# Will this change to a Trainium2 kernel pass its check?

The kernel runs 3 model parts in a row (tinyllama, hgrn, minicpm2) on the 8 cores of one Trainium2 chip. It is written with Tile and Bass and kept as a source tree under src/, which a build step joins into one file. The check builds it, runs it in the instruction-level simulator with the race detector on, and compares the outputs with a reference. The source before the change passes.

## The change

~~~diff
--- a/src/hgrn/output.py
+++ b/src/hgrn/output.py
@@ -18,24 +18,24 @@
     if i == 2:
         cx.stream.free("wo2", m)
     return bank, m
+def residual(cx, s, i):
+    nc, p = cx.nc, s.p
+    cx.hold_pool(s.y0[i], p.b_o_in)
+    s.res[i] = cx.pool.tick(nc.gpsimd.tensor_tensor(p.res[:, i, :], p.y0[i][:, 0:OWN], p.b_o[:], ALU.add))
+    cx.hold_pool(*cx.exchange.ends(f"y0t{i}"))
+    s.clear[i] = cx.pool.tick(nc.gpsimd.memset(p.x1m[i][64:128, T : 2 * T], 0.0))
 def finish(cx, s, i):
     nc, p = cx.nc, s.p
-    cx.hold_pool(s.y0[i], p.b_o_in, *s.flow_free)
-    res = cx.pool.tick(nc.gpsimd.tensor_tensor(p.res[:, i, :], p.y0[i][:, 0:OWN], p.b_o[:], ALU.add))
-    if i == 0:
-        for t in range(3):
-            cx.hold_pool(*s.msg_free)
-            s.x1m_clear = cx.pool.tick(nc.gpsimd.memset(p.x1m[t][64:128, T : 2 * T], 0.0))
     bank, m = _columns(cx, s, i)
     xb = p.xb[i % 2]
-    cx.hold(nc.vector, m, res, s.x1_turned.get(i - 2))
+    cx.hold(nc.vector, m, s.res[i], s.flow_free, s.x1_turned.get(i - 2))
     b = cx.dve.tick(nc.vector.tensor_tensor(xb[:], bank.f[:, 0:OWN], p.res[:, i, :], ALU.add))
     s.x1[i] = cx.dve.tick(nc.vector.tensor_tensor(p.x1[:, i, :], bank.f[:, 0:OWN], p.res[:, i, :], ALU.add))
     cx.arena.wide.give(bank, s.x1[i])
     yield
-    cx.hold(nc.scalar, *s.msg_free)
+    cx.hold(nc.scalar, s.clear[i])
     end = turn_out(cx, xb, OWN, p.x1m[i], s.vectors.col("h_g_m", 2), b)
     s.x1_turned[i] = cx.pe.now()
     stat = squares(cx, p.junk[:, 0:OWN], p.x1[:, i, :], p.x1m[i][:].bitcast(F32)[:, 128:129], s.x1[i])
-    s.x1all[i] = cx.exchange.gather(f"x1_2{i}", p.x1all[i][:], p.x1m[i][:], end, stat, s.x1m_clear)
+    s.x1all[i] = cx.exchange.gather(f"x1_2{i}", p.x1all[i][:], p.x1m[i][:], end, stat, s.clear[i])
 
--- a/src/hgrn/plan.py
+++ b/src/hgrn/plan.py
@@ -19,9 +19,8 @@
     p.xb = [tile("early", f"xb2_{i}", [128, 192]) for i in range(2)]
     arena.reuse("early", 17920)
     p.x1m = [tile("early", f"x1m2_{i}", [128, 258]) for i in three]
-    arena.reuse("flow")
-    p.x1 = tile("flow", "x1_2", [128, 3, 192], F32)
-    p.res = tile("flow", "res2", [128, 3, 192], F32)
-    p.y1 = [tile("flow", f"y1_{i}", [128, 192]) for i in three]
+    p.x1 = tile("flow", "x1_2", [128, 3, 192], F32, at=0)
+    p.res = tile("flow", "res2", [128, 3, 192], F32, at=7776)
+    p.y1 = [tile("flow", f"y1_{i}", [128, 192], at=4608 + 384 * i) for i in three]
     return p
 
--- a/src/minicpm2/weights.py
+++ b/src/minicpm2/weights.py
@@ -8,15 +8,15 @@
     qkv = []
     for n, lo, w in (("w_q", 0, OWN), ("w_k", OWN, E), ("w_v", OWN + E, E)):
         qkv += paired(ins[n], lo, w, OWN)
-    calm = lambda name, shape, pieces, step: Load(name, shape, cut(pieces, step), calm=True)
+    small = lambda name, shape, pieces, step: Load(name, shape, cut(pieces, step))
     down = [(lambda t: t[:].rearrange("p (c j) n -> p c (j n)", j=FF_BLOCKS), ins["w_down"].rearrange("(c p j) n -> p c (j n)", p=FF_ROWS, j=FF_BLOCKS))]
     return [
         Load("k3", [128, N, BLOCKS * E], cache("k_past")),
         Load("wqkv3", [128, 12, QKV], qkv),
         Load("v3", [128, N, BLOCKS * E], cache("v_past")),
-        calm("wo3", [64, 8 * GROUPS, OWN], plain(ins["w_o"], p=64), 12),
-        calm("wgu3", [128, 12, 2 * FF], paired(ins["w_gate"], 0, FF, OWN) + paired(ins["w_up"], FF, FF, OWN), 2),
-        calm("wd3", [FF_ROWS, 32, OWN], down, 4),
+        small("wo3", [64, 8 * GROUPS, OWN], plain(ins["w_o"], p=64), 12),
+        small("wgu3", [128, 12, 2 * FF], paired(ins["w_gate"], 0, FF, OWN) + paired(ins["w_up"], FF, FF, OWN), 2),
+        small("wd3", [FF_ROWS, 32, OWN], down, 4),
     ]
 def vectors(ins):
     return [("m_" + n, ins[n]) for n in ("g_a", "g_m")]
--- a/src/schedule.py
+++ b/src/schedule.py
@@ -73,13 +73,16 @@
     keep_warm(cx, 2, "wo")
     step(attends[1])
     t.own.turn()
-    keep_warm(cx, 2, "wo")
+    keep_warm(cx, 4, "wo")
     step(attends[2])
-    run(attends[1], outputs[1])
-    step(x1s[0])
-    step(attends[2], attends[2])
+    run(attends[1])
+    keep_warm(cx, 3, "wo")
+    run(outputs[1])
+    keep_warm(cx, 3, "wo")
+    step(x1s[0], attends[2])
+    keep_warm(cx, 3, "wo")
     run(x1s[0], attends[2], outputs[2])
-    keep_warm(cx, 4, "wo")
+    keep_warm(cx, 4, "w_gate")
     step(x1s[1])
     t_in.join_columns(cx, t)
     weave(ins[0], x1s[1], pause(2), x1s[2])
@@ -92,9 +95,8 @@
     m_weights.shape_rotary(cx, m.p)
     run(ins[2])
     run(outs[0])
-    run(outs[1])
-    weave(outs[2], pause(1), t.ends[0])
-    run(t.ends[1])
+    run(outs[1], outs[2])
+    run(*t.ends[:2])
 def keep_warm(cx, count, name="w_q"):
     w, here = cx.stream.get(name)
     warm(cx, count, w[:].rearrange("p k n -> p (k n)")[:, 0:512], here)
@@ -103,12 +105,15 @@
     h.glu_done, h.trail_free = t.glu_done, [t.down[2]]
     h_gates.join_columns(cx, h)
     gates, h.x1s = ([f(cx, h, i) for i in three] for f in (h_gates.gates, h_output.finish))
+    h_output.residual(cx, h, 0)
+    h_output.residual(cx, h, 1)
     keep_warm(cx, 6, "yuf")
     run(gates[0])
     h_output.send(cx, h, 0)
     step(t.ends[2])
     weave(gates[1], pause(2), t.ends[2])
-    h.msg_free, h.flow_free = cx.exchange.ends("y0"), [t.y0[2]]
+    h.flow_free = t.y0[2]
+    h_output.residual(cx, h, 2)
     h_output.send(cx, h, 1)
     keep_warm(cx, 6, "yuf")
     step(h.x1s[0])
@@ -118,10 +123,11 @@
 def recurrence_feed_forward(cx, t, h):
     ins = [h_in.ffn_in(cx, h, i) for i in range(3)]
     out = lambda i, slot, *before: h_out.ffn_out(cx, h, i, slot, *cx.exchange.ends(*before))
-    weave(ins[0], pause(1), h.x1s[1], pause(6), h.x1s[2])
+    weave(ins[0], pause(1), h.x1s[1])
     run(out(0, 0, "part"))
     t_out.send_rows(cx, t)
-    run(ins[1])
+    step(h.x1s[2])
+    weave(ins[1], h.x1s[2])
     run(out(1, 1, "part"))
     run(ins[2])
     run(out(2, 0, "half0"))
--- a/src/states.py
+++ b/src/states.py
@@ -14,13 +14,13 @@
     t.own = Vectors(cx, "own_g", ["g", "g+"], t_weights.own_pieces(cx, ti), cx.nc.gpsimd, step=2, shuffle=t_output.own_order)
     t.gains = Vectors(cx, "gains", range(16), t_weights.gain_pieces(ti), cx.nc.scalar, step=16, area="parts", at=0)
     t.mixed, t.x1all, t.y0T, h.mixed, h.x1all, h.parts = {}, {}, {}, {}, {}, {}
-    cx.stream = Stream(cx, order_of_loads(cx, t, h, ti, hi, mi))
+    cx.stream = Stream(cx, order_of_loads(cx, t, h, m, ti, hi, mi))
     t.p = t_plan.plan(cx)
     h.p = h_plan.plan(cx, t.p)
     m.p = m_plan.plan(cx, h.p)
     for s, names in (
         (t, "x_read r hT projected turned v qkT p_read pT_read attended mixT x1 x1_turned hid parts down y0 rows"),
-        (h, "prepared s x1 x1_turned hid y1"),
+        (h, "prepared s res clear x1 x1_turned hid y1"),
     ):
         for n in names.split():
             setattr(s, n, {})
@@ -28,10 +28,10 @@
     h.y0T, h.y0, h.trailed, h.done, h.gate_free = t.y0T, t.y0, [None, None], [None, None], [None, None]
     m.keys, h.rows = {}, []
     return t, h, m
-def order_of_loads(cx, t, h, ti, hi, mi):
-    sent = lambda name: Gate(lambda: next(iter(cx.exchange.ends(name)), None))
+def order_of_loads(cx, t, h, m, ti, hi, mi):
+    gate = lambda marks, i: Gate(lambda: marks.get(i))
     first, down = (lambda v: (v[:-3], v[-3:]))(t_weights.loads(cx, ti))
     hgrn, minicpm2 = h_weights.loads(hi), m_weights.loads(mi)
-    gate = lambda marks, i: Gate(lambda: marks.get(i))
-    return [*first, gate(t.x1all, 1), *hgrn[:2], *down, *hgrn[2:4], gate(h.x1all, 0), hgrn[4], gate(h.x1all, 2), *minicpm2]
+    entered = Gate(lambda: getattr(m, "xall", None))
+    return [*first, gate(t.x1all, 0), *hgrn[:2], *down, *hgrn[2:], gate(h.x1all, 1), *minicpm2[:3], entered, *minicpm2[3:]]
 
~~~

## Review

The diff moves gates between the loads in src/states.py, drops calm from three loads in src/minicpm2/weights.py and adds a gate. This look, taken from the Stream call in src/states.py, asks how src/common/stream.py treats Gate, calm and order.

~~~text
$ cat -n src/common/stream.py | sed -n '1,80p'
1	from src.common.order import Mark
2	class Load:
3	    def __init__(self, name, shape, pieces, calm=False):
4	        self.name, self.shape, self.pieces, self.calm = name, shape, pieces, calm
5	        self.after, self.freed, self.mark, self.tile = [], None, None, None
6	    def bytes(self):
7	        n = 2
8	        for x in self.shape[1:]:
9	            n *= x
10	        return -(-n // 32) * 32
11	class Pad:
12	    def __init__(self, size):
13	        self.size = size
14	class Gate:
15	    def __init__(self, mark):
16	        self.mark = mark
17	class Stream:
18	    SEMS = 14
19	    def __init__(self, cx, loads):
20	        self.cx, self.queue = cx, [x for x in loads if not isinstance(x, Pad)]
21	        self.loads = {x.name: x for x in loads if isinstance(x, Load)}
22	        self.sems = [cx.tc.alloc_semaphore(f"stream{k}") for k in range(self.SEMS)]
23	        self.calm_sems = [cx.tc.alloc_semaphore(f"calm{k}") for k in range(2)]
24	        self.counts, self.sent = {}, 0
25	        size = cx.arena.end["ring"] - cx.arena.start["ring"]
26	        head, live = 0, []
27	        for x in loads:
28	            if isinstance(x, Pad):
29	                head += x.size
30	            if not isinstance(x, Load):
31	                continue
32	            if head + x.bytes() > size:
33	                head = 0
34	            lo, hi = head, head + x.bytes()
35	            x.after = [y for a, b, y in live if a < hi and lo < b]
36	            left = [(a, min(b, lo), y) for a, b, y in live if a < lo] + [(max(a, hi), b, y) for a, b, y in live if b > hi]
37	            live = left + [(lo, hi, x)]
38	            x.tile = cx.arena.tile("ring", x.name, x.shape, at=lo)
39	            head = hi
40	    def advance(self):
41	        cx, nc = self.cx, self.cx.nc
42	        while self.queue and self._may_go(self.queue[0]):
43	            x = self.queue.pop(0)
44	            if isinstance(x, Gate):
45	                cx.hold(nc.sync, x.mark())
46	                continue
47	            if callable(x):
48	                x()
49	                continue
50	            if not x.pieces:
51	                x.mark = [m for y in x.after for m in y.freed]
52	                continue
53	            for y in x.after:
54	                cx.hold(nc.sync, *y.freed)
55	            if x.calm:
56	                for n, piece in enumerate(x.pieces):
57	                    x.mark = [x.mark[-1] if n else None, self._send(x, [piece], self.calm_sems[n % 2])]
58	            else:
59	                self.sent += 1
60	                x.mark = self._send(x, x.pieces, self.sems[self.sent % self.SEMS])
61	    def _send(self, x, pieces, sem):
62	        sp, count = self.cx.nc.sync, self.counts.get(sem.name, 0)
63	        if count:
64	            self.cx.hold(sp, Mark(sem, count))
65	        for part, source in pieces:
66	            source = source(sp) if callable(source) else source
67	            sp.dma_start(out=part(x.tile), in_=source).then_inc(sem, 16)
68	            count += 16
69	        self.counts[sem.name] = count
70	        return Mark(sem, count)
71	    def _may_go(self, x):
72	        return x.mark() is not None if isinstance(x, Gate) else callable(x) or all(y.freed is not None for y in x.after)
73	    def get(self, name):
74	        self.advance()
75	        x = self.loads[name]
76	        assert x.mark is not None, f"{name} has not been sent for"
77	        return x.tile, x.mark
78	    def free(self, name, *marks):
79	        self.loads[name].freed = marks
80	        self.advance()
~~~

The printed lines show a Gate holds nc.sync, calm sends the pieces one by one on two semaphores in turn and makes the mark a list, and ring placement follows list order. From t_weights.loads in the src/states.py hunk: which loads, pads and callables of the first stage does the slice of the last three split, and what area do the gains use?

~~~text
$ cat -n src/tinyllama/weights.py | sed -n '1,60p'
1	from concourse import bass
2	from src.common.order import Mark
3	from src.common.rows import plain
4	from src.common.stream import Load, Pad
5	from src.common.types import ALU
6	from src.tinyllama.config import D, FF, HALF, KEYS, NEXT, NEXT_D, OWN, QUERY, REST, STEP, T, TILES, WHOLE
7	def loads(cx, ins):
8	    x = [Load(f"x{i}", [128, D], [(lambda t: t[:], ins["x"][T * i : T * i + T, :])]) for i in range(TILES)]
9	    view = lambda n: ins[n].rearrange("(p j) n -> p (j n)", j=STEP)
10	    qkv = [Load(n, [128, 16, w], [(lambda t: t[:].rearrange("p j n -> p (j n)"), view(n))]) for n, w in (("w_q", QUERY), ("w_k", KEYS), ("w_v", KEYS))]
11	    gu = [Load(n, [128, 16, FF], _rows_of_x1(ins[n])) for n in ("w_gate", "w_up")]
12	    down = ins["w_down"][0 : 128 * WHOLE, :].rearrange("(k p) n -> p k n", p=128)
13	    wd = [Load(f"wd{j}", [128, 2, D], [(lambda t: t[:], down[:, 2 * j : 2 * j + 2, :])]) for j in range(2)]
14	    wd.append(Load("wd2", [128, 2, D], [(lambda t: t[:, 0, :], down[:, 4, :]), (lambda t: t[0:HALF, 1, :], ins["w_down"][128 * WHOLE : FF, :])]))
15	    return [
16	        x[0],
17	        *qkv,
18	        *x[1:],
19	        Load("wo", [128, 2, D], plain(ins["w_o"])),
20	        Pad(6144),
21	        *gu,
22	        Load("gu_half", [128, 16, 2 * HALF], []),
23	        *wd,
24	    ]
25	def _rows_of_x1(w):
26	    own, rest = w[0:NEXT_D, :].rearrange("(c r) n -> r c n", r=NEXT), w[NEXT_D:, :].rearrange("(c r) n -> r c n", r=REST)
27	    tiles = lambda t: t[:].rearrange("p (c h) n -> p c h n", h=2)
28	    return [(lambda t: tiles(t)[:, :, 0], own[0:128]), (lambda t: tiles(t)[0:128:2, :, 1], own[128:NEXT]), (lambda t: tiles(t)[1:128:2, :, 1], rest)]
29	def gain_pieces(ins):
30	    return [(0, slice(0, D), ins["g_a"][:])]
31	def own_pieces(cx, ins):
32	    g = ins["g_m"]
33	    return [
34	        (0, slice(0, NEXT), lambda e: g[bass.ds(cx.pid(e) * NEXT, NEXT)]),
35	        (0, slice(NEXT, OWN), lambda e: g[bass.ds(cx.pid(e) * REST + NEXT_D, REST)]),
36	    ]
37	def own_columns(cx, p):
38	    pool, sem = cx.nc.gpsimd, cx.tc.alloc_semaphore("xown_in")
39	    x, pid = cx.inputs("tinyllama")["x"].rearrange("(i p) n -> p i n", p=T), cx.pid(cx.nc.gpsimd)
40	    pool.dma_start(out=p.xown[:, :, 0:NEXT], in_=x[:, :, bass.ds(pid * NEXT, NEXT)]).then_inc(sem, 16)
41	    pool.dma_start(out=p.xown[:, :, NEXT:OWN], in_=x[:, :, bass.ds(pid * REST + NEXT_D, REST)]).then_inc(sem, 16)
42	    p.xown_in = Mark(sem, 32)
43	def rotary(cx, p, tiles):
44	    ins, sem = cx.inputs("tinyllama"), cx.tc.alloc_semaphore(f"rotary{tiles.start}_in")
45	    for j, n in enumerate(("cos", "sin")):
46	        src = ins[n].rearrange("(i p) e -> p i e", p=128)[:, tiles]
47	        cx.nc.scalar.dma_start(out=p.cs[:, tiles, j, :], in_=src).then_inc(sem, 16)
48	    p.cs_in[tiles.start] = Mark(sem, 32)
49	def shape_rotary(cx, p, tiles):
50	    dve = cx.nc.vector
51	    cx.hold(dve, p.cs_in[tiles.start])
52	    for h in range(2):
53	        half = slice(32 * h, 32 * h + 32)
54	        cx.dve.tick(dve.tensor_copy(p.cos[:, tiles, half], p.cs[:, tiles, 0, :]))
55	        end = cx.dve.tick(dve.tensor_scalar(p.sin[:, tiles, half], p.cs[:, tiles, 1, :], (-1.0, 1.0)[h], None, ALU.mult))
56	    p.ready.update({i: end for i in range(tiles.start, tiles.stop)})
~~~

Taken from the src/schedule.py hunks, and printed beside the weights: in what order do the generators run before and after the changed lines, and where does each load get its consumer?

~~~text
$ cat -n src/schedule.py | sed -n '30,109p'
30	            cx.exchange.finish()
31	            arrived(cx, [m.p.y2all], [m.y2all])
32	        cx.nc.sync.dma_start(out=outs[2][:, :], in_=flat(m.p.y2all))
33	def prompt(cx, t, h, m):
34	    three = range(3)
35	    projects, attends, outputs, x1s, ins, outs, t.ends = ([f(cx, t, i) for i in three] for f in (t_project.project, t_attend.attend, t_output.output, t_output.finish, t_in.ffn_in, t_out.ffn_out, t_out.finish))
36	    entries = [t_entry.entry(cx, t, i) for i in three]
37	    cx.stream.advance()
38	    t.vectors.clear()
39	    cx.consts.identity(t.gains.load, lambda: t_weights.rotary(cx, t.p, slice(0, 1)), cx.consts.load_mask)
40	    t.gains.turn()
41	    run(entries[0])
42	    t_weights.rotary(cx, t.p, slice(1, 3))
43	    cx.consts.load_own()
44	    cx.exchange.open()
45	    t.own.load()
46	    t_weights.own_columns(cx, t.p)
47	    x, here = cx.stream.get("x0")
48	    warm(cx, 8, x[:, 0:512], here)
49	    cx.stream.free("x0", *t.x_read[0], cx.pe.now())
50	    t_weights.shape_rotary(cx, t.p, slice(0, 1))
51	    step(projects[0], projects[0])
52	    cx.consts.shape_mask()
53	    keep_warm(cx, 9)
54	    run(projects[0])
55	    keep_warm(cx, 3)
56	    step(attends[0], entries[1], entries[1], attends[0])
57	    t_weights.shape_rotary(cx, t.p, slice(1, 3))
58	    keep_warm(cx, 2)
59	    step(projects[1], attends[0])
60	    run(entries[1])
61	    cx.stream.free("x1", *t.x_read[1])
62	    step(projects[1])
63	    run(attends[0])
64	    step(entries[2])
65	    keep_warm(cx, 3)
66	    run(outputs[0], projects[1])
67	    step(entries[2], projects[2], attends[1])
68	    run(entries[2])
69	    cx.stream.free("x2", *t.x_read[2])
70	    step(projects[2], attends[1])
71	    keep_warm(cx, 7, "wo")
72	    run(projects[2])
73	    keep_warm(cx, 2, "wo")
74	    step(attends[1])
75	    t.own.turn()
76	    keep_warm(cx, 2, "wo")
77	    step(attends[2])
78	    run(attends[1], outputs[1])
79	    step(x1s[0])
80	    step(attends[2], attends[2])
81	    run(x1s[0], attends[2], outputs[2])
82	    keep_warm(cx, 4, "wo")
83	    step(x1s[1])
84	    t_in.join_columns(cx, t)
85	    weave(ins[0], x1s[1], pause(2), x1s[2])
86	    t.vectors.load(t.vectors.cleared)
87	    h_weights.bias(cx, h.p)
88	    m_weights.rotary(cx, m.p)
89	    run(ins[1])
90	    t.vectors.turn()
91	    h_weights.forget_bias(cx, h)
92	    m_weights.shape_rotary(cx, m.p)
93	    run(ins[2])
94	    run(outs[0])
95	    run(outs[1])
96	    weave(outs[2], pause(1), t.ends[0])
97	    run(t.ends[1])
98	def keep_warm(cx, count, name="w_q"):
99	    w, here = cx.stream.get(name)
100	    warm(cx, count, w[:].rearrange("p k n -> p (k n)")[:, 0:512], here)
101	def recurrence(cx, t, h):
102	    three = range(3)
103	    h.glu_done, h.trail_free = t.glu_done, [t.down[2]]
104	    h_gates.join_columns(cx, h)
105	    gates, h.x1s = ([f(cx, h, i) for i in three] for f in (h_gates.gates, h_output.finish))
106	    keep_warm(cx, 6, "yuf")
107	    run(gates[0])
108	    h_output.send(cx, h, 0)
109	    step(t.ends[2])
~~~

The weights lines show w_gate and w_up in three pieces each and wd0 to wd2 as the last three; gains lie in area parts as src/states.py sets. From outputs and x1s in the schedule hunk: when is wo freed, what banks are taken, and which loop awaits the new warm-up calls?

~~~text
$ cat -n src/tinyllama/output.py | sed -n '1,75p'
1	from src.common.norm import squares
2	from src.common.pipes import turn_out
3	from src.common.reduce import add_parts, groups_of, send_partial
4	from src.common.types import ALU, F32
5	from src.tinyllama.config import NEXT, REST, T
6	def output(cx, s, i):
7	    p = s.p
8	    w, here = cx.stream.get("wo")
9	    lhs = [p.mixT[i][:, 128 * k : 128 * k + 128] for k in range(2)]
10	    s.mixed[i] = yield from send_partial(cx, f"mix{i}", p.stage[i % 2], p.mixed[i], groups_of(NEXT, REST), lhs, [w[:, k, :] for k in range(2)], here, s.mixT[i], *cx.exchange.ends(f"mix{i - 2}"))
11	    if i == 2:
12	        cx.stream.free("wo", cx.pe.now())
13	def blocks(t, j):
14	    return t[:, 128 * j : 128 * j + 128].rearrange("p (h r) -> p r h", h=2) if j else t[:, 0:128]
15	def own_order(stage, loaded):
16	    out = stage.rearrange("g (r j) -> g j r", j=2)
17	    return [(out[:, 0], loaded[:, 0:128]), (out[:, 1].rearrange("g (r h) -> g r h", h=2), blocks(loaded, 1))]
18	def finish(cx, s, i):
19	    nc, p = cx.nc, s.p
20	    bank, m = add_parts(cx, p.mixed[i], slice(0, T), s.mixed[i])
21	    cx.hold(nc.vector, m, p.xown_in, s.x1_turned.get(i - 2))
22	    xb = p.xb[i % 2]
23	    for j in range(2):
24	        out = xb[:, 128 * j : 128 * j + 128]
25	        out = out.rearrange("p (r h) -> p r h", h=2) if j else out
26	        b = cx.dve.tick(nc.vector.tensor_tensor(out, blocks(bank.f, j), blocks(p.xown[:, i, :], j), ALU.add))
27	    s.x1[i] = cx.dve.tick(nc.vector.tensor_tensor(p.x1[:, i, :], bank.f[:, 0:256], p.xown[:, i, :], ALU.add))
28	    cx.arena.wide.give(bank, s.x1[i])
29	    yield
30	    end = turn_out(cx, xb, 256, p.x1m[i], s.own.cols[:], b, s.own.ready)
31	    s.x1_turned[i] = cx.pe.now()
32	    stat = squares(cx, p.junk[:], p.x1[:, i, :], p.x1m[i][:].bitcast(F32)[:, 128:129], s.x1[i])
33	    s.x1all[i] = cx.exchange.gather(f"x1{i}", p.x1all[i][:], p.x1m[i][:], end, stat)
~~~

The lines show wo is freed at line 12 only when i is 2, after the added warm-ups, while warm-up and free of wo follow the schedule. From at=0, at=4608 and at=7776 in the plan hunk: where do flow tiles lie in every plan, how large is flow, and what does reuse do?

~~~text
$ grep -rnE '"flow"|def reuse|def tile|flow_free|\bxall\b|msg_free|x1m_clear|y0t|ARENA|"early"' src
src/main.py:5:def tile_stack_tinyllama_hgrn_minicpm2_kernel(tc, ins, outs):
src/minicpm2/output.py:18:    s.x1all = cx.exchange.gather("x13", p.xall[1][:], p.xm[1][:], end, stat)
src/minicpm2/project.py:12:    x = p.xall[0]
src/minicpm2/project.py:13:    joined = join_halves(cx, x[:], N, N, s.xall)
src/minicpm2/project.py:14:    r = gathered_root(cx, p.cols[0:N, 0:3], x[:], 8, D, N, s.xall)
src/minicpm2/project.py:17:    m = cx.pe.tick(chain(cx, bank.f[0:N, 0:QKV], [(t, w[:, k, :]) for k, t in enumerate(operand(x))], {0: [*free, here, s.xall], 8: [joined]}))
src/minicpm2/plan.py:10:    p.xall = [tile("entry", f"xall3_{i}", [128, 8, 50], at=800 * i) for i in range(2)]
src/minicpm2/plan.py:14:    arena.reuse("early", 13312)
src/minicpm2/plan.py:15:    p.xm = [tile("early", f"xm3_{i}", [128, 50]) for i in range(2)]
src/minicpm2/plan.py:16:    p.res = tile("early", "res3", [N, OWN], F32)
src/minicpm2/plan.py:17:    p.x1 = tile("early", "x1_3", [N, OWN], F32)
src/minicpm2/plan.py:18:    p.xb = tile("early", "xb3", [N, OWN])
src/minicpm2/plan.py:19:    p.mix = tile("early", "mix3", [64, GROUPS, PAIRS, 2])
src/minicpm2/plan.py:20:    p.hT = tile("early", "hT3", [120, 4 * N])
src/minicpm2/plan.py:21:    p.y2 = tile("early", "y2", [N, OWN])
src/minicpm2/ffn.py:11:    x = p.xall[1]
src/minicpm2/entry.py:24:    s.xall = cx.exchange.gather("x3", p.xall[0][:], p.xm[0][:], end, stat)
src/schedule.py:111:    h.msg_free, h.flow_free = cx.exchange.ends("y0"), [t.y0[2]]
src/schedule.py:140:    h_out.send_rows(cx, h, (0, 1), m.xall)
src/common/arena.py:5:    "early": 20128,
src/common/arena.py:6:    "flow": 10368,
src/common/arena.py:40:    def tile(self, area, name, shape, dtype=BF16, at=None):
src/common/arena.py:47:    def reuse(self, area, at=0):
src/tinyllama/ffn_out.py:28:    s.y0T[i] = cx.exchange.gather(f"y0t{i}", s.next.y0T[i][:], p.y0m[i][:], out, stat)
src/tinyllama/plan.py:10:    p.junk = tile("early", "junk", [128, 256], F32)
src/tinyllama/plan.py:11:    p.hT = [tile("early", f"hT{i}", [128, 16, 128]) for i in three]
src/tinyllama/plan.py:12:    p.qkT = tile("early", "qkT", [128, 3, 384])
src/tinyllama/plan.py:13:    p.v = tile("early", "v", [128, 3, 64])
src/tinyllama/plan.py:14:    p.first, p.second = (tile("early", n, [128, 5, 64], F32) for n in ("first", "second"))
src/tinyllama/plan.py:15:    p.rot = [tile("early", f"rot{i}", [128, 6, 64]) for i in range(2)]
src/tinyllama/plan.py:16:    cx.arena.reuse("early", 1024)
src/tinyllama/plan.py:17:    p.glu = [tile("early", f"glu{i}", [128, 512], F32) for i in three]
src/tinyllama/plan.py:18:    p.row = [tile("early", f"row{i}", [128, 128], F32) for i in three]
src/tinyllama/plan.py:19:    cx.arena.reuse("early", 13312)
src/tinyllama/plan.py:20:    p.hid = [tile("early", f"hid{i}", [128, 768]) for i in three]
src/tinyllama/plan.py:21:    p.y0m = [tile("early", f"y0m{i}", [128, 258]) for i in three]
src/tinyllama/plan.py:22:    p.mixT = [tile("flow", f"mixT{i}", [128, 256]) for i in three]
src/tinyllama/plan.py:23:    p.x1 = tile("flow", "x1", [128, 3, 256], F32)
src/tinyllama/plan.py:24:    p.x1m = [tile("flow", f"x1m{i}", [128, 258]) for i in three]
src/tinyllama/plan.py:25:    p.y0 = [tile("flow", f"y0_{i}", [128, 256]) for i in three]
(57 lines in all)
~~~

The listing shows flow is 10368 bytes, tinyllama's flow tiles in order mixT, x1, x1m, y0, and y0t issued at src/tinyllama/ffn_out.py line 28; seventeen of its lines were cut off, so tile rounding stays open. From those tiles: what do src/hgrn/plan.py and the rest of the hgrn folder place and hold?

~~~text
$ grep -rnE 'tile\(|reuse|\.res\b|x1m|b_o|\.x1\b|\.free\(|stream.get|flow_free|msg_free|\.y1\b|ends\(|Load\(|return \[' src/hgrn
src/hgrn/ffn_out.py:6:    w, here = cx.stream.get("h_wd")
src/hgrn/ffn_out.py:13:    cx.hold(nc.vector, m, s.x1[i])
src/hgrn/ffn_out.py:14:    s.y1[i] = cx.dve.tick(nc.vector.tensor_tensor(p.y1[i][:], bank.f[:, 0:OWN], p.x1[:, i, :], ALU.add))
src/hgrn/ffn_out.py:15:    cx.arena.wide.give(bank, s.y1[i])
src/hgrn/ffn_out.py:17:    pairs = [(s.p.parts[i][:].rearrange("p c n -> p (c n)"), s.p.y1[i][:]) for i in tiles]
src/hgrn/ffn_out.py:18:    s.rows.append(cx.exchange.to_first(f"y1r{tiles[0]}", pairs, *(s.y1[i] for i in tiles), *after))
src/hgrn/gates.py:7:    w, here = cx.stream.get("yuf")
src/hgrn/gates.py:8:    half, room = cx.stream.get("yu_half")
src/hgrn/gates.py:19:    w, here = cx.stream.get("yuf")
src/hgrn/gates.py:20:    half, _ = cx.stream.get("yu_half")
src/hgrn/gates.py:40:        cx.stream.free("yuf", m)
src/hgrn/gates.py:41:        cx.stream.free("yu_half", m)
src/hgrn/config.py:6:    return [every[:, k, 0:T] for k in range(8)] + [every[:, 2 * k, T : 2 * T] for k in range(4)]
src/hgrn/output.py:9:    w, here = cx.stream.get("wo2")
src/hgrn/output.py:19:        cx.stream.free("wo2", m)
src/hgrn/output.py:23:    cx.hold_pool(s.y0[i], p.b_o_in, *s.flow_free)
src/hgrn/output.py:24:    res = cx.pool.tick(nc.gpsimd.tensor_tensor(p.res[:, i, :], p.y0[i][:, 0:OWN], p.b_o[:], ALU.add))
src/hgrn/output.py:27:            cx.hold_pool(*s.msg_free)
src/hgrn/output.py:28:            s.x1m_clear = cx.pool.tick(nc.gpsimd.memset(p.x1m[t][64:128, T : 2 * T], 0.0))
src/hgrn/output.py:32:    b = cx.dve.tick(nc.vector.tensor_tensor(xb[:], bank.f[:, 0:OWN], p.res[:, i, :], ALU.add))
src/hgrn/output.py:33:    s.x1[i] = cx.dve.tick(nc.vector.tensor_tensor(p.x1[:, i, :], bank.f[:, 0:OWN], p.res[:, i, :], ALU.add))
src/hgrn/output.py:34:    cx.arena.wide.give(bank, s.x1[i])
src/hgrn/output.py:36:    cx.hold(nc.scalar, *s.msg_free)
src/hgrn/output.py:37:    end = turn_out(cx, xb, OWN, p.x1m[i], s.vectors.col("h_g_m", 2), b)
src/hgrn/output.py:39:    stat = squares(cx, p.junk[:, 0:OWN], p.x1[:, i, :], p.x1m[i][:].bitcast(F32)[:, 128:129], s.x1[i])
src/hgrn/output.py:40:    s.x1all[i] = cx.exchange.gather(f"x1_2{i}", p.x1all[i][:], p.x1m[i][:], end, stat, s.x1m_clear)
src/hgrn/plan.py:6:    p.b_f, p.b_o = tile("const", "b_f2", [128, 2], F32), tile("const", "b_o2", [128, 192])
src/hgrn/plan.py:7:    p.cols = tile("const", "cols2", [128, 16], F32)
src/hgrn/plan.py:8:    p.y0T = [tile("entry", f"y0T{i}", [128, 8, 258], at=4128 * i) for i in three]
src/hgrn/plan.py:9:    p.mixed = [tile("parts", f"mixed2_{i}", [128, 8, 192], at=4096 * i) for i in three]
src/hgrn/plan.py:10:    p.x1all = [tile("entry", f"x1all2_{i}", [128, 8, 258], at=4128 * i) for i in three]
src/hgrn/plan.py:11:    p.parts = [tile("parts", f"parts2_{i}", [128, 8, 192], at=4096 * i) for i in three]
src/hgrn/plan.py:12:    p.gate = tile("work", "gate_a", [128, 3, 128], F32, at=8192), tile("work", "gate_b", [64, 3, 128], F32, at=9728)
src/hgrn/plan.py:13:    p.soft = tile("work", "soft_a", [128, 3, 128], F32, at=11264), tile("work", "soft_b", [64, 3, 128], F32, at=12800)
src/hgrn/plan.py:14:    p.hid = [tile("work", f"hid2_{i}", [128, 512], at=at) for i, at in enumerate((6144, 7168, 14336))]
src/hgrn/plan.py:15:    p.stage = [tile("work", f"stage_h{i}", [128, 8, 192], at=3072 * i) for i in range(2)]
src/hgrn/plan.py:16:    arena.reuse("early", 13312)
src/hgrn/plan.py:17:    p.trail = [tile("early", f"trail{i}", [128, 2, 128], F32) for i in range(2)]
src/hgrn/plan.py:18:    p.sm = [tile("early", f"sm{i}", [128, 192]) for i in three]
src/hgrn/plan.py:19:    p.xb = [tile("early", f"xb2_{i}", [128, 192]) for i in range(2)]
(58 lines in all)
~~~

From the x1m clear that waits for the y0t mark in the src/hgrn/output.py hunk: who sets y0 and y0m, which marks does the y0t gather hold, and is it already issued when residual is called?

~~~text
$ cat -n src/tinyllama/ffn_out.py | sed -n '1,45p'
1	from src.common.norm import squares
2	from src.common.pipes import turn_out
3	from src.common.reduce import add_parts, groups_of, send_partial
4	from src.common.types import ALU, F32
5	from src.tinyllama.config import HALF, NEXT, NEXT_D, REST, T, WHOLE
6	def ffn_out(cx, s, i):
7	    p = s.p
8	    w = [cx.stream.get(f"wd{j}") for j in range(3)]
9	    hid = [p.hid[i][:, T * k : T * k + T] for k in range(WHOLE)] + [p.hid[i][0:HALF, T * WHOLE : T * WHOLE + T]]
10	    rows = [w[k // 2][0][:, k % 2, :] for k in range(WHOLE)] + [w[2][0][0:HALF, 1, :]]
11	    here = [mark for _, mark in w]
12	    slot = (2, 0, 1)[i]
13	    s.parts[i] = yield from send_partial(cx, f"part{i}", p.stage[slot], p.parts[i], groups_of(NEXT, REST), hid, rows, *here, s.hid[i], s.attended[2], *cx.exchange.ends("mix"))
14	    s.down[i] = cx.pe.now()
15	    if i == 2:
16	        for j in range(3):
17	            cx.stream.free(f"wd{j}", s.down[i])
18	def finish(cx, s, i):
19	    nc, p = cx.nc, s.p
20	    bank, m = add_parts(cx, p.parts[i], slice(0, T), s.parts[i])
21	    y = p.y0[i]
22	    cx.hold(nc.vector, m, s.x1[i])
23	    s.y0[i] = end = cx.dve.tick(nc.vector.tensor_tensor(y[:], bank.f[:, 0:256], p.x1[:, i, :], ALU.add))
24	    cx.arena.wide.give(bank, end)
25	    yield
26	    out = turn_out(cx, y, 256, p.y0m[i], s.vectors.col("h_g_a", 2), end, s.vectors.ready)
27	    stat = squares(cx, p.junk[:, 0:NEXT], y[:, 0:NEXT], p.y0m[i][:].bitcast(F32)[:, 128:129], end)
28	    s.y0T[i] = cx.exchange.gather(f"y0t{i}", s.next.y0T[i][:], p.y0m[i][:], out, stat)
29	def send_rows(cx, s):
30	    pairs = []
31	    for y, every in zip(s.p.y0, s.p.mixed):
32	        rows = every[:].rearrange("p c n -> p (c n)")
33	        pairs += [(rows[:, 0:NEXT_D], y[:, 0:NEXT]), (rows[:, NEXT_D:], y[:, NEXT:])]
34	    s.rows = [cx.exchange.to_first("rows", pairs, *s.y0.values())]
~~~

From cx.arena.reuse and at= in the src/hgrn/plan.py hunk: how does src/common/arena.py round a tile and treat at, and what cursor does it leave for later tiles?

~~~text
$ cat -n src/common/arena.py | sed -n '1,75p'
1	from src.common.types import BF16, F32, U8
2	AREAS = {
3	    "const": 6944,
4	    "ring": 121856,
5	    "early": 20128,
6	    "flow": 10368,
7	    "mix": 12288,
8	    "entry": 12416,
9	    "parts": 12288,
10	    "work": 16512,
11	}
12	class Placed:
13	    def __init__(self, arena, tensor):
14	        self.arena, self.tensor, self.name, self.shape = arena, tensor, tensor.name, tensor.shape
15	    def __getitem__(self, key):
16	        self.arena.touched[self.name] = self
17	        return self.tensor[key]
18	class Bank(Placed):
19	    f = property(lambda self: self[:])
20	    h = property(lambda self: self[:].bitcast(BF16))
21	class Ring:
22	    def __init__(self, banks):
23	        self.left = [(b, ()) for b in banks]
24	    def take(self):
25	        return self.left.pop(0)
26	    def give(self, bank, *marks):
27	        self.left.append((bank, marks))
28	class Arena:
29	    def __init__(self, nc, stack):
30	        self.nc, self.touched = nc, {}
31	        pad = -nc.sbuf_base % 32
32	        base = nc.sbuf_base + pad
33	        self.slab = stack.enter_context(nc.sbuf_tensor("arena", [128, pad + sum(AREAS.values())], U8))
34	        self.start, self.end, self.used = {}, {}, {}
35	        for name, size in AREAS.items():
36	            self.start[name], self.end[name], self.used[name] = base, base + size, base
37	            base += size
38	        self.banks = [Bank(self, stack.enter_context(nc.psum_tensor(f"bank{i}", [128, 512], F32))) for i in range(8)]
39	        self.small, self.wide = Ring(self.banks[0:2]), Ring(self.banks[2:8])
40	    def tile(self, area, name, shape, dtype=BF16, at=None):
41	        size = (4 if dtype == F32 else 2) * _product(shape[1:])
42	        offset = self.used[area] if at is None else self.start[area] + at
43	        assert offset + size <= self.end[area], f"{name}: {size} bytes at {offset - self.start[area]} of area {area}"
44	        if at is None:
45	            self.used[area] = -(-(offset + size) // 32) * 32
46	        return Placed(self, self.nc.alloc_sbuf_tensor_at(name, list(shape), dtype, offset=offset))
47	    def reuse(self, area, at=0):
48	        self.used[area] = self.start[area] + at
49	def _product(xs):
50	    n = 1
51	    for x in xs:
52	        n *= x
53	    return n
~~~

Arena rounds by 32, so y1 stays at 4608 to 5760 and t.y0 ends at 1536+3072+3*544+1536=7776, where res begins; each t.ends generator issues its y0t gather within its second step. From ends, hold_pool and warm in the diff: how do they match names, flatten marks and take banks?

~~~text
$ grep -rnE 'def (ends|hold|hold_pool|warm|run|step|weave|pause|turn_out|squares|send_partial|to_first|gather)\b|small\.(take|give)|wide\.(take|give)|startswith|send_partial\(|engine = |isinstance\(' src
src/minicpm2/output.py:9:    bank, free = cx.arena.wide.take()
src/minicpm2/output.py:15:    cx.arena.wide.give(bank, s.x1)
src/minicpm2/values.py:17:    cx.arena.small.give(bank, end)
src/minicpm2/values.py:18:    out, free = cx.arena.wide.take()
src/minicpm2/values.py:33:    cx.arena.wide.give(out, end)
src/minicpm2/project.py:16:    bank, free = cx.arena.wide.take()
src/minicpm2/project.py:22:    cx.arena.wide.give(bank, s.v)
src/minicpm2/project.py:31:    cx.arena.small.give(bank, s.operands)
src/minicpm2/ffn.py:16:        bank, free = cx.arena.wide.take()
src/minicpm2/ffn.py:23:        cx.arena.wide.give(b, read, end)
src/minicpm2/ffn.py:27:    cx.arena.small.give(bank, end)
src/minicpm2/ffn.py:32:    bank, free = cx.arena.wide.take()
src/minicpm2/ffn.py:38:    cx.arena.wide.give(bank, end)
src/minicpm2/cache.py:18:        cx.arena.small.give(bank, s.keys[i])
src/minicpm2/scores.py:13:        bank, free = cx.arena.wide.take()
src/minicpm2/scores.py:32:        cx.arena.wide.give(bank, end)
src/minicpm2/entry.py:8:    (rows, free_rows), (cols, free_cols) = cx.arena.wide.take(), cx.arena.small.take()
src/minicpm2/entry.py:19:    cx.arena.small.give(cols, end)
src/minicpm2/entry.py:22:    cx.arena.wide.give(rows, s.res)
src/common/norm.py:2:def squares(cx, junk, x, out, *after):
src/common/norm.py:21:    bank, free = cx.arena.small.take()
src/common/norm.py:26:    cx.arena.small.give(bank, end)
src/common/reduce.py:7:def send_partial(cx, name, stage, every, groups, lhs, weights, *after, cut=0, then=()):
src/common/reduce.py:16:        banks[j], free = cx.arena.wide.take()
src/common/reduce.py:35:        cx.arena.wide.give(bank, end)
src/common/reduce.py:41:    bank, free = cx.arena.wide.take()
src/common/stream.py:20:        self.cx, self.queue = cx, [x for x in loads if not isinstance(x, Pad)]
src/common/stream.py:21:        self.loads = {x.name: x for x in loads if isinstance(x, Load)}
src/common/stream.py:28:            if isinstance(x, Pad):
src/common/stream.py:30:            if not isinstance(x, Load):
src/common/stream.py:44:            if isinstance(x, Gate):
src/common/stream.py:72:        return x.mark() is not None if isinstance(x, Gate) else callable(x) or all(y.freed is not None for y in x.after)
src/common/order.py:17:            if isinstance(m, list):
src/common/order.py:26:def run(*stages):
src/common/order.py:30:def step(*stages):
src/common/order.py:33:def pause(gaps):
src/common/order.py:39:def weave(main, *others):
src/common/rope.py:11:    for o in out if isinstance(out, list) else [out]:
src/common/vectors.py:5:        self.cx, self.name, self.step, self.pieces, self.engine = cx, name, step, pieces, engine
src/common/vectors.py:17:            dst = self.loaded[rows, cols] if isinstance(rows, slice) else self.loaded[rows : rows + 1, cols]
(109 lines in all)
~~~

Marks may be lists at src/common/order.py line 17, and stage banks come from wide.take in src/common/reduce.py; matching in ends was cut off. From send_partial and gather, already seen in output.py: in src/common/exchange.py, how are slots, remote semaphores and sends ordered, and what does ends return?

~~~text
$ cat -n src/common/exchange.py | sed -n '1,80p'
1	from functools import reduce
2	from operator import and_
3	from concourse.replica_groups import get_cc_xor_peer_info
4	from src.common.order import Mark
5	from src.common.types import F32, I32
6	NODE = 128
7	class Exchange:
8	    ARRIVALS = 16
9	    def __init__(self, cx):
10	        self.cx, self.sent = cx, []
11	    def gather(self, name, every, mine, *after):
12	        return self._send(name, every, mine, after, repeat="R p f -> S p R f")
13	    def scatter(self, name, every, mine, *after):
14	        return self._send(name, every, mine, after, rearrange="R p (S f) -> S p R f")
15	    def _send(self, name, every, mine, after, **pattern):
16	        cx, pool = self.cx, self.cx.nc.gpsimd
17	        arrived, done = (cx.tc.alloc_semaphore(f"{name}_{end}") for end in ("in", "out"))
18	        cx.hold(pool, *after)
19	        pool.remote_dma_broadcast_einops(every.bitcast(I32), mine.bitcast(I32), remote_sem=arrived, local_sem=done, **pattern)
20	        end = Mark(done, pool.remote_dma_broadcast_local_sem_inc)
21	        self.sent.append((name, end))
22	        return Mark(arrived, self.ARRIVALS)
23	    def to_first(self, name, tiles, *after):
24	        cx, pool = self.cx, self.cx.nc.gpsimd
25	        arrived, done = (cx.tc.alloc_semaphore(f"{name}_{end}") for end in ("in", "out"))
26	        cx.hold(pool, *after)
27	        for arm in pool.switch_core_id(n=NODE):
28	            routes = [get_cc_xor_peer_info(arm.logical - arm.logical % 8 + r, r) for r in range(8)]
29	            mask = reduce(and_, (x.peer_dma_mask for x in routes))
30	            each, mine = len(tiles) * mask.bit_count(), routes[arm.logical % 8]
31	            for every, own in tiles:
32	                lo, n = arm.logical % 8 * own.shape[1], own.shape[1]
33	                pool.remote_dma(every[:, lo : lo + n], own, remote_sem=arrived, local_sem=done, pid=mine.peer_pid, routing_id=mine.peer_routing_id, dma_engine_mask=mask)
34	            if arm.logical % 8:
35	                pool.sem_inc(arrived, 8 * each)
36	        self.sent.append((name, Mark(done, each)))
37	        return Mark(arrived, 8 * each)
38	    def open(self):
39	        cx, t = self.cx, self.cx.consts.minus_half
40	        every = cx.arena.tile("const", "hello", [128, 8, 1], F32)
41	        self.opened = self.gather("hello", every[:], t[:], cx.consts.half_ready)
42	    def ends(self, *kinds):
43	        return [end for name, end in self.sent if name.startswith(kinds)]
44	    def finish(self):
45	        self.cx.hold(self.cx.nc.gpsimd, self.opened, *self.ends(""))
~~~

Ends returns local completion marks of sends already emitted whose names match, so y0t marks exist when t.ends ran. From stage tiles of h and the calm loads: which names do the send_partial calls use, how is each weight mark consumed, and which other tiles lie in flow?

~~~text
$ grep -rnE 'send_partial\(cx|tile\("flow"|here\)|here,|here\[|\*here|calm|stage_|t_here|stream\.get\("w(o3|gu3|d3)|f"stage' src
src/minicpm2/warm.py:5:    warm(cx, count, w[:, 0, 0:QKV], here)
src/minicpm2/output.py:7:    w, here = cx.stream.get("wo3")
src/minicpm2/output.py:10:    m = cx.pe.tick(chain(cx, bank.f[0:N, 0:OWN], [(x[:, k // GROUPS, N * (k % GROUPS) : N * (k % GROUPS) + N], w[:, k, :]) for k in range(8 * GROUPS)], {0: [*free, here, s.mixall]}))
src/minicpm2/values.py:19:    cx.hold(nc.tensor, *free, end, here, s.v)
src/minicpm2/project.py:17:    m = cx.pe.tick(chain(cx, bank.f[0:N, 0:QKV], [(t, w[:, k, :]) for k, t in enumerate(operand(x))], {0: [*free, here, s.xall], 8: [joined]}))
src/minicpm2/weights.py:11:    calm = lambda name, shape, pieces, step: Load(name, shape, cut(pieces, step), calm=True)
src/minicpm2/weights.py:17:        calm("wo3", [64, 8 * GROUPS, OWN], plain(ins["w_o"], p=64), 12),
src/minicpm2/weights.py:18:        calm("wgu3", [128, 12, 2 * FF], paired(ins["w_gate"], 0, FF, OWN) + paired(ins["w_up"], FF, FF, OWN), 2),
src/minicpm2/weights.py:19:        calm("wd3", [FF_ROWS, 32, OWN], down, 4),
src/minicpm2/ffn.py:10:    w, here = cx.stream.get("wgu3")
src/minicpm2/ffn.py:17:        m = cx.pe.tick(chain(cx, bank.f[0:N, 0:FF], [(t, w[:, k, FF * h : FF * h + FF]) for k, t in enumerate(operand(x))], {0: [*free, here, s.x1all], 8: [joined]}))
src/minicpm2/ffn.py:31:    w, here = cx.stream.get("wd3")
src/minicpm2/ffn.py:33:    m = cx.pe.tick(chain(cx, bank.f[0:N, 0:OWN], [(p.hall[:, k // FF_BLOCKS, N * (k % FF_BLOCKS) : N * (k % FF_BLOCKS) + N], w[:, k, :]) for k in range(8 * FF_BLOCKS)], {0: [*free, here, s.hall]}))
src/minicpm2/cache.py:11:        bank, m = turn(cx, blocks, here)
src/schedule.py:48:    warm(cx, 8, x[:, 0:512], here)
src/schedule.py:100:    warm(cx, count, w[:].rearrange("p k n -> p (k n)")[:, 0:512], here)
src/common/reduce.py:7:def send_partial(cx, name, stage, every, groups, lhs, weights, *after, cut=0, then=()):
src/common/stream.py:3:    def __init__(self, name, shape, pieces, calm=False):
src/common/stream.py:4:        self.name, self.shape, self.pieces, self.calm = name, shape, pieces, calm
src/common/stream.py:23:        self.calm_sems = [cx.tc.alloc_semaphore(f"calm{k}") for k in range(2)]
src/common/stream.py:55:            if x.calm:
src/common/stream.py:57:                    x.mark = [x.mark[-1] if n else None, self._send(x, [piece], self.calm_sems[n % 2])]
src/common/consts.py:27:        cx.hold(nc.vector, here)
src/common/vectors.py:28:        cx.hold(nc.tensor, *free, here, cx.consts.ready)
src/tinyllama/ffn_out.py:13:    s.parts[i] = yield from send_partial(cx, f"part{i}", p.stage[slot], p.parts[i], groups_of(NEXT, REST), hid, rows, *here, s.hid[i], s.attended[2], *cx.exchange.ends("mix"))
src/tinyllama/output.py:10:    s.mixed[i] = yield from send_partial(cx, f"mix{i}", p.stage[i % 2], p.mixed[i], groups_of(NEXT, REST), lhs, [w[:, k, :] for k in range(2)], here, s.mixT[i], *cx.exchange.ends(f"mix{i - 2}"))
src/tinyllama/project.py:12:        waits[0].append(here)
src/tinyllama/plan.py:22:    p.mixT = [tile("flow", f"mixT{i}", [128, 256]) for i in three]
src/tinyllama/plan.py:23:    p.x1 = tile("flow", "x1", [128, 3, 256], F32)
src/tinyllama/plan.py:24:    p.x1m = [tile("flow", f"x1m{i}", [128, 258]) for i in three]
src/tinyllama/plan.py:25:    p.y0 = [tile("flow", f"y0_{i}", [128, 256]) for i in three]
src/tinyllama/plan.py:26:    p.xb = [tile("flow", f"xb{i}", [128, 256]) for i in range(2)]
src/tinyllama/plan.py:27:    p.xown = tile("flow", "xown", [128, 3, 256])
src/tinyllama/plan.py:32:    p.stage = [tile("work", f"stage{i}", [128, 8, 256]) for i in range(2)]
src/tinyllama/ffn_in.py:9:        cx.hold_pool(here, *room)
src/tinyllama/ffn_in.py:29:        waits = [*free, here, arrived]
src/tinyllama/entry.py:11:        bank, m = turn(cx, [(lambda h, k=k: h[:, 128 * k : 128 * k + 128], x[:, k0 + k :: STEP]) for k in range(8)], here)
src/tinyllama/entry.py:26:    squared = squares(cx, p.wide_junk[:], x[:], ss, here)
src/build.py:75:        module, there, line = self.names[name]
src/build.py:76:        return load(module).resolve(there, f"{path_of(self.name)}:{line}")
(50 lines in all)
~~~

From the schedule hunks of recurrence and recurrence_feed_forward, after the names of the sends: where do the third x1 stage, out(0), the entry that sets m.xall and the later load consumers run relative to each other?

~~~text
$ cat -n src/schedule.py | sed -n '101,165p'
101	def recurrence(cx, t, h):
102	    three = range(3)
103	    h.glu_done, h.trail_free = t.glu_done, [t.down[2]]
104	    h_gates.join_columns(cx, h)
105	    gates, h.x1s = ([f(cx, h, i) for i in three] for f in (h_gates.gates, h_output.finish))
106	    keep_warm(cx, 6, "yuf")
107	    run(gates[0])
108	    h_output.send(cx, h, 0)
109	    step(t.ends[2])
110	    weave(gates[1], pause(2), t.ends[2])
111	    h.msg_free, h.flow_free = cx.exchange.ends("y0"), [t.y0[2]]
112	    h_output.send(cx, h, 1)
113	    keep_warm(cx, 6, "yuf")
114	    step(h.x1s[0])
115	    weave(gates[2], pause(1), h.x1s[0])
116	    h_output.send(cx, h, 2)
117	    keep_warm(cx, 6, "wo2")
118	def recurrence_feed_forward(cx, t, h):
119	    ins = [h_in.ffn_in(cx, h, i) for i in range(3)]
120	    out = lambda i, slot, *before: h_out.ffn_out(cx, h, i, slot, *cx.exchange.ends(*before))
121	    weave(ins[0], pause(1), h.x1s[1], pause(6), h.x1s[2])
122	    run(out(0, 0, "part"))
123	    t_out.send_rows(cx, t)
124	    run(ins[1])
125	    run(out(1, 1, "part"))
126	    run(ins[2])
127	    run(out(2, 0, "half0"))
128	    cx.stream.free("h_wd", cx.pe.now())
129	def decode_attention(cx, t, h, m):
130	    keys = m_cache.turn_keys(cx, m)
131	    for _ in range(5):
132	        step(keys)
133	    for i in (2, 0, 1):
134	        h_out.finish(cx, h, i)
135	    m.y1, m.early_free, m.hidden_free = h.y1[2], [h.x1[2]], cx.pe.now()
136	    m_entry.entry(cx, m)
137	    m_project.clear_queries(cx, m)
138	    run(keys)
139	    m_warm.warm_up(cx, m, 16)
140	    h_out.send_rows(cx, h, (0, 1), m.xall)
141	    m_project.project(cx, m)
142	    m_warm.warm_up(cx, m, 4)
143	    m_scores.scores(cx, m)
144	    m_warm.warm_up(cx, m, 10)
145	    m_values.values(cx, m)
146	    m_warm.warm_up(cx, m, 16)
147	    m_output.output(cx, m)
148	    m_warm.warm_up(cx, m, 14)
149	def decode_hidden(cx, h, m):
150	    h_out.send_rows(cx, h, (2,), m.mixall, m.x1all)
151	    m_ffn.ffn_in(cx, m)
152	    m_warm.warm_up(cx, m, 12)
153	    arrived(cx, h.p.parts, [*h.rows, m.hall])
154	def arrived(cx, tiles, marks):
155	    sp = cx.nc.sync
156	    cx.hold(sp, *marks)
157	    sp.clobber_nop([sp.lower_ap(t[:]) for t in tiles])
158	def flat(tile):
159	    return tile[:].rearrange("p c n -> p (c n)")
160	def store(cx, out, tiles):
161	    for i, t in enumerate(tiles):
162	        cx.nc.sync.dma_start(out=out[128 * i : 128 * i + 128, :], in_=flat(t))
~~~

The lines place t.xb and t.xown at 7776 to 10336 under the moved res, show the entry before the wo3, wgu3 and wd3 consumers, and show list-free use of their marks; the names of h_output.send were not shown. Does the check agree that the moved residual and later out(0) order stay covered?

## Verdict

1. h.res moves to flow 7776-10080 and loses the flow_free wait. With 32-byte rounding (arena.py:45), t.xb and t.xown occupy 7776-10336 (1536+3072+3*544+1536=7776; then 2*512+1536). residual is emitted after y0[0]: DVE, after its xown reads (output.py:26-27); its own parts[0] follows PE transposes of xb, emitted before ffn_out(0). Likely covered, and the risk that weighs most.
2. h.x1 keeps offset 0, y1 keeps 4608; finish now waits for t.y0[2] on DVE, where Pool waited for it before.
3. The x1m clear formerly waited for all y0 sends. x1m[i] and y0m[i] share 17920+544i; the clear waits for y0t{i}, issued before each residual, and ACT and the gather wait for clear[i].
4. wo is freed at output.py:12; warm-ups on wo precede it, and the later one uses w_gate, whose ring bytes no load takes before its free (stream.py:53,72).
5. Ring order is unchanged. Gates wait for gathers already emitted; m.xall comes at schedule.py:136, before output gets wo3, and get advances the queue. Each _send waits for its semaphore's earlier count; the uses accept a plain Mark.
6. x1s[2] moves behind out(0). parts2_0 overlaps mixed2_0, not mixed2_2. Bank counts in the new attends order stay open. They weigh as likely safe.

Forecast: passes.

## The check

~~~text
tile_stack_tinyllama_hgrn_minicpm2.py: 46 modules, 1665 lines
Relative error of output 0 in the simulator: 4.345e-03
Relative error of output 1 in the simulator: 6.004e-03
Relative error of output 2 in the simulator: 5.919e-03
1 passed
~~~

## What the pass rests on

The check passed, so the open bank counts did no harm. Pool already waits inside each y0t gather for marks after y0, which likely makes the y0[i] wait redundant, but not the wait for that send to finish. Without the y0t completion wait in residual, does the clear of x1m collide with the sends of y0m?

In src/hgrn/output.py, residual clears x1m[i] rows 64 to 127, columns T to 2T, on Pool. Those bytes lie in y0m[i], since both start at 17920+544i in early. Issuing the y0t gather on Pool does not wait for its DMA to read y0m; in residual, only the local completion mark from exchange.ends does. Without that wait the memset can overwrite y0m while the send reads it, so the kernel should fail with a data race between memset and remote DMA.

~~~diff
--- a/src/hgrn/output.py
+++ b/src/hgrn/output.py
@@ -22,7 +22,6 @@
     nc, p = cx.nc, s.p
     cx.hold_pool(s.y0[i], p.b_o_in)
     s.res[i] = cx.pool.tick(nc.gpsimd.tensor_tensor(p.res[:, i, :], p.y0[i][:, 0:OWN], p.b_o[:], ALU.add))
-    cx.hold_pool(*cx.exchange.ends(f"y0t{i}"))
     s.clear[i] = cx.pool.tick(nc.gpsimd.memset(p.x1m[i][64:128, T : 2 * T], 0.0))
 def finish(cx, s, i):
     nc, p = cx.nc, s.p
~~~

The build succeeds and the simulator run fails with RaceCondition between the Pool memset of an x1m2 tile and the y0t send's read of the y0m tile in the same bytes.

~~~text
tile_stack_tinyllama_hgrn_minicpm2.py: 46 modules, 1664 lines
E   concourse.bass_interp.WorkerRaceCondition: Worker process crashed during simulation: 1 (exit code 1), 2 (exit code 1), 3 (exit code 1), 4 (exit code 1), 5 (exit code 1), 6 (exit code 1), 7 (exit code 1)
E   Worker 1 raised bass_rust.RaceCondition: Serialization hazard (Pool instruction with Q7 core 4 writing SBUF partitions 64-79 then Pool instruction with Q7 core 0 writing SBUF partitions 64-79): the earlier instruction is Pool instruction #36 and engine Pool is only synchronized with Pool instructions through #35 when the current instruction issues; two Q7 cores both reading, or both writing, the same 16 SBUF partitions at the same time can corrupt data and hang the Pool engine (seen on trn2 hardware). Make the Pool engine wait for the earlier instruction's completion before it issues the current one.
E   Earlier instruction:
E   I-2019 :  PL TensorTensor wait:S[b_o2_in]>=16 out=[dt.float32@timed_kernel/res2_223_set:[[576, 128], [1, 192]]] in=[dt.bfloat16@timed_kernel/y0_0_167_set:[[256, 128], [1, 192]], dt.bfloat16@timed_kernel/b_o2_189_set:[[192, 128], [1, 192]]] op=AluOpType.add  update:S[pool]++1 layer=timed_kernel
E   Current instruction:
E   I-2020 :  PL Memset out=[dt.bfloat16@timed_kernel/x1m2_0_219_set+16640:[[258, 64], [1, 128]]] mode=Const constant=0  update:S[pool]++1 layer=timed_kernel
E   (The other workers' errors are in this exception's `raised`, and on stderr.)
1 failed
~~~

## Why

The verdict "passes" was right. In src/hgrn/output.py, residual calls cx.hold_pool between the Pool addition into res2 and the Pool memset of x1m2_i. With that call removed, worker 1 raised RaceCondition: Pool instruction #36, the addition, was not known complete when the memset issued, and Q7 cores 4 and 0 both write partitions 64-79.

The try slipped in taking the removed call for the y0t wait alone. The y0t gathers are emitted before the addition, so their marks cannot cover it; the call evidently also orders the memset after the addition. Whether the memset clashes with the send's read of y0m stays untested.

With a hold_pool call between the res addition and the x1m memset that follows it, both versions passed; without it, the run failed.

Read before the verdict: src/common/stream.py:1-80, src/tinyllama/weights.py:1-60, src/schedule.py:30-109, src/tinyllama/output.py:1-75, src/tinyllama/ffn_out.py:1-45, src/common/arena.py:1-75, src/common/exchange.py:1-80, src/schedule.py:101-165.
